# Will this change to a Trainium2 kernel pass its check?

The kernel runs 3 model parts in a row (aimv2, helium, llama1b) on the 8 cores of one Trainium2 chip. It is written with Tile and Bass and kept as a source tree under src/, which a build step joins into one file. The check builds it, runs it in the instruction-level simulator with the race detector on, and compares the outputs with a reference. The source before the change passes.

## The change

~~~diff
--- a/src/aimv2/stages.py
+++ b/src/aimv2/stages.py
@@ -5,12 +5,14 @@
 from src.common import norms, pe
 from src.helium import angles, fold
 from src.helium import loads as h_loads
+from src.llama1b import cache
 from src.llama1b import loads as l_loads
 def attention(K):
     with K.section("aimv2_attention") as (nc, A, L, W, R):
         nc.scalar.preload_act_table_set(norms.TABLES)
         loads.first(nc, A, W, K.ins, K.table)
         norms.constants(nc, A, L)
+        cache.constants(nc, A, L)
         loads.output(nc, A, W, K.ins, 0)
         K.pid = nc.sync.partition_id()
         loads.second(nc, A, W, K.ins, K.pid)
@@ -19,12 +21,13 @@
         h_loads.small(nc, A, W, K.ins)
         l_loads.small(nc, A, W, K.ins)
         loads.choice(nc, A, W, K.table, K.pid)
+        h_loads.raw("q", (0,))(nc, A, W, K.ins)
         front.run(nc, A, L, W, R)
     K.X.move(K.A["a_mixS"][:, :, :], K.A["a_mixT"][:, :], "mix", rearrange="R e (S t) -> S e R t", sizes=dict(R=8, S=8, t=64))
 def output(K):
+    K.resume("mix", h_loads.raw("q", (1,)), h_loads.raw("k"), loads.fourth)
     with K.section("helium_twice") as (nc, A, L, W, R):
         angles.twice(nc, A, L, W)
-    K.resume("mix", h_loads.raw("q"), h_loads.raw("k"))
     K.warm(12)
     with K.section("aimv2_output") as (nc, A, L, W, R):
         n = projection.residual(nc, A, L, W, R)
@@ -38,7 +41,7 @@
         L.ends(A, pe="a_wo a_mixS a_sq ones consts", act="a_xrT a_x1 a_sq a_rs eps", dve="a_xrT a_x1 a_xg a_g a_rs")
     for c in range(3):
         K.X.move(K.A[f"a_hmT{c}"][:, :, :, :], K.A[f"a_hm{c}"][:, :, :], repeat="R p k t -> S p R k t")
-    K.resume("last", loads.fourth, h_loads.raw("v"), h_loads.output(0, 1))
+    K.resume("last", h_loads.raw("v"), h_loads.output(0, 1, 2))
     with K.section("helium_fold_q") as (nc, A, L, W, R):
         fold.gains(nc, A, L, W)
         fold.chunks(nc, A, L, W, "q", range(6))
@@ -71,13 +74,14 @@
         for name in names:
             at = closing.reduce(nc, A, L, R, name)
             if c < 2:
-                s = closing.squares(nc, A, L, name, at)
-        if c < 2:
-            closing.factor(nc, A, L, R, c, s)
-        L.ends(A, pe="consts")
+                closing.squares(nc, A, L, name, at)
+        L.ends(A, pe="consts", act=f"a_ysq{c}" if c < 2 else "")
     if c < 2:
         K.X.move(K.A[f"a_yT{c}"][:, :, :, :], K.A[f"a_y{c}"][:, :, :], repeat="R p k t -> S p R k t")
-        K.X.move(K.A[f"a_yrsA{c}"][:, :, :], K.A[f"a_yrs{c}"][:, :], repeat="R p t -> S p R t")
+def factor(K, c):
+    with K.section(f"aimv2_factor{c}") as (nc, A, L, W, R):
+        closing.factor(nc, A, L, R, c, 0)
+    K.X.move(K.A[f"a_yrsA{c}"][:, :, :], K.A[f"a_yrs{c}"][:, :], repeat="R p t -> S p R t")
 def rows(K):
     K.X.settle("parts")
     for c in range(3):
--- a/src/helium/loads.py
+++ b/src/helium/loads.py
@@ -2,10 +2,10 @@
     W.load("h_g2", ins["helium_g_a"][:].rearrange("(c p k) -> p c k", c=2, k=8))
     for c, name in enumerate(("helium_cos", "helium_sin")):
         W.load("h_cs", ins[name][:, :].rearrange("(p i) e -> p i e", i=3), part=A["h_cs"][:, c, :, :], key=("h_cs", c))
-def raw(name):
+def raw(name, halves=(0, 1)):
     def load(nc, A, W, ins):
         parts = 2 if name == "q" else 1
-        for c in range(2):
+        for c in halves:
             for h in range(parts):
                 ks = slice(8 // parts * h, 8 // parts * (h + 1))
                 W.load("h_w" + name, ins["helium_w_" + name][c * 1024:(c + 1) * 1024, :].rearrange("(p k) m -> p k m", k=8)[:, ks, :],
--- a/src/helium/qkv.py
+++ b/src/helium/qkv.py
@@ -10,21 +10,27 @@
         out = A.f32(bank)[:, c * w:(c + 1) * w].rearrange("p (i r t) -> p r i t", r=8, t=16)
         last = pe.group(nc, out, ((A[name][:, k, at:at + 128], y[:, :, k, :].rearrange("p r (i t) -> p r i t", t=16)) for k in range(8)))
     return bank, L.pe.up(last)
-def run(nc, A, L, R, part):
+def first(nc, A, L, R, part):
+    cs = rope.tables(nc, A, L, R, part, rope.factors(nc, A, L, R, part))
+    bank, n = product(nc, A, L, R, part, 0)
+    L.dve.hold(nc.vector, cs)
+    d = rope.products(nc, A, L, part, bank, n, 0, 2)
+    R.free(bank, L.dve)
+    L.ends(A, pe="h_fq h_fk", dve=f"h_csT h_csr{part}")
+    return d
+def second(nc, A, L, R, part, d=0):
     w = 128 * (1 + part)
-    (kq, n0), (qv, n1) = (product(nc, A, L, R, part, first) for first in (0, 2))
-    L.dve.hold(nc.vector, rope.tables(nc, A, L, part, rope.factors(nc, A, L, R, part)))
-    d0 = rope.products(nc, A, L, part, kq, n0, 0, 2)
-    R.free(kq, L.dve)
-    d1 = rope.products(nc, A, L, part, qv, n1, 2, 3)
+    bank, n = product(nc, A, L, R, part, 2)
+    rope.sums(nc, A, L, R, part, 0, 2, d)
+    L.dve.hold(nc.vector, d)
+    d = rope.products(nc, A, L, part, bank, n, 2, 3)
     v = A[f"h_vb{part}"][:, :]
-    n = L.dve.up(nc.vector.tensor_tensor(out=v, in0=A.f32(qv)[:, w:2 * w], in1=A[f"h_rs{part}"][:, :], op=ALU.mult))
-    R.free(qv, L.dve)
-    for a, b, at in ((0, 2, d0), (2, 3, d1)):
-        rope.sums(nc, A, L, R, part, a, b, at)
+    n = L.dve.up(nc.vector.tensor_tensor(out=v, in0=A.f32(bank)[:, w:2 * w], in1=A[f"h_rs{part}"][:, :], op=ALU.mult))
+    R.free(bank, L.dve)
+    rope.sums(nc, A, L, R, part, 2, 3, d)
     L.dve.hold(nc.tensor, n)
     evac.turned(nc, A, L, R, "act", [v[:, i * 128:(i + 1) * 128] for i in range(1 + part)], consts.get(A, "ident"),
                 128, 128, A["h_v"][:, part:2 * part + 1, :], "p (i e) -> p i e", e=128)
-    L.ends(A, pe=f"a_yT{part} h_fq h_fk h_fv h_qc{part} h_vb{part} consts", act="h_qr h_v",
-           dve=f"h_csT h_rs{part} h_csr{part} h_qc{part} h_vb{part}")
+    L.ends(A, pe=f"a_yT{part} h_fq h_fv h_qc{part} h_vb{part} consts", act="h_qr h_v",
+           dve=f"h_rs{part} h_csr{part} h_qc{part} h_vb{part}")
 
--- a/src/helium/rope.py
+++ b/src/helium/rope.py
@@ -1,20 +1,24 @@
 from concourse import mybir
 from src.common import consts, evac, pe
 ALU = mybir.AluOpType
-def factors(nc, A, L, R, part):
+def factors(nc, A, L, R, part, owners=slice(0, 8)):
     w, bank = 128 * (1 + part), R.take(nc.tensor)
-    out = A.f32(bank)[:, 0:w]
-    n = L.pe.up(nc.tensor.matmul(out.rearrange("p (i r t) -> p r i t", r=8, t=16), A["row1"][:, :],
-                                 A[f"a_yrsA{part}"][:, :, :].rearrange("p r (i t) -> p r i t", t=16), start=True, stop=True))
+    view = A.f32(bank)[:, 0:w].rearrange("p (i r t) -> p r i t", r=8, t=16)
+    row = A[f"a_yrsA{part}"][:, :, :].rearrange("p r (i t) -> p r i t", t=16)
+    n = L.pe.up(nc.tensor.matmul(view[:, owners, :, :], A["row1"][:, :], row[:, owners, :, :], start=True, stop=True))
     L.pe.last(A[f"a_yrsA{part}"], A["row1"])
-    return evac.leave(nc, A, L, R, "dve", bank, n, A[f"h_rs{part}"][:, :], out)[1]
-def tables(nc, A, L, part, at, some=None):
-    L.dve.hold(nc.vector, at)
-    first, here = 128 * part, some or slice(0, 128 * (1 + part))
-    rs, w = A[f"h_rs{part}"][:, here], here.stop - here.start
-    return L.dve.up(nc.vector.tensor_tensor(
+    return bank, n
+def tables(nc, A, L, R, part, factors, here=None):
+    bank, n = factors
+    first, here = 128 * part, here or slice(0, 128 * (1 + part))
+    rs, w = A.f32(bank)[:, here], here.stop - here.start
+    L.pe.hold(nc.vector, n)
+    n = L.dve.up(nc.vector.tensor_tensor(
         out=A[f"h_csr{part}"][:, :, here], in0=A["h_csT"][:, :, first + here.start:first + here.stop],
         in1=rs.unsqueeze(1).to_broadcast((128, 2, w)), op=ALU.mult))
+    L.dve.up(nc.vector.tensor_copy(out=A[f"h_rs{part}"][:, here], in_=rs))
+    R.free(bank, L.dve)
+    return n
 def products(nc, A, L, part, bank, at, a, b):
     w = 128 * (1 + part)
     L.pe.hold(nc.vector, at)
--- a/src/helium/scout.py
+++ b/src/helium/scout.py
@@ -4,15 +4,18 @@
 ALU = mybir.AluOpType
 def project(nc, A, L, R):
     y, banks = A["a_yT0"], [R.take(nc.tensor) for _ in range(2)]
-    for bank, name, at, first, step in ((0, "h_fk", 0, 0, 1), (0, "h_fq", 0, 32, 2), (0, "h_fq", 128, 48, 2), (1, "h_fv", 0, 0, 1)):
+    def some(bank, name, at, first, step):
         out = A.f32(banks[bank])[:, first:first + 32 // step].rearrange("p (r t) -> p r t", r=2)
-        last = pe.group(nc, out, ((A[name][:, k, at:at + 128], y[:, 0:2, k, step - 1::step]) for k in range(8)))
-        if at or bank:
-            L.pe.up(last)
+        return pe.group(nc, out, ((A[name][:, k, at:at + 128], y[:, 0:2, k, step - 1::step]) for k in range(8)))
+    some(0, "h_fk", 0, 0, 1)
+    some(0, "h_fq", 0, 32, 2)
+    n = L.pe.up(some(0, "h_fq", 128, 48, 2))
+    rs = rope.factors(nc, A, L, R, 0, slice(0, 2))
+    v = L.pe.up(some(1, "h_fv", 0, 0, 1))
     L.ends(A, pe="a_yT0 h_fq h_fk h_fv")
-    return banks, (L.pe.n - 1, L.pe.n)
-def rotate(nc, A, L, R, banks, at):
-    n = rope.tables(nc, A, L, 0, rope.factors(nc, A, L, R, 0), slice(0, 32))
+    return banks, (n, v), rs
+def rotate(nc, A, L, R, banks, at, rs):
+    n = rope.tables(nc, A, L, R, 0, rs, slice(0, 32))
     L.pe.hold(nc.vector, at[0])
     L.dve.hold(nc.vector, n)
     x, cs = A.f32(banks[0]), A["h_csr0"]
@@ -24,6 +27,7 @@
         in1=cs[:, :, 1:32:2].unsqueeze(2).to_broadcast((128, 2, 2, 16)), op=ALU.mult))
     R.free(banks[0], L.dve)
     L.pe.hold(nc.vector, at[1])
+    L.dve.hold(nc.vector, n)
     v = L.dve.up(nc.vector.tensor_tensor(out=A["s_vb"][:, :], in0=A.f32(banks[1])[:, 0:32], in1=A["h_rs0"][:, 0:32], op=ALU.mult))
     R.free(banks[1], L.dve)
     bank = R.take(nc.tensor)
@@ -52,8 +56,12 @@
     lane.hold(nc.tensor, n)
     evac.product(nc, A, L, R, "dve", [(A["s_v"][:, :], A["s_pT"][:, :])], 128, 32, A["h_scout"][:, :, :].rearrange("p h t -> p (h t)"))
     L.dve.last(A["h_scout"])
+def touch(nc, A, L):
+    for name in ("h_csr0", "h_rs0", "s_qc", "s_qr", "s_vb", "s_p", "s_pT", "s_stat"):
+        t = A[name]
+        L.dve.up(nc.vector.memset(t[:, 0:1, 0:1] if len(t.shape) == 3 else t[:, 0:1], 0.0))
+        L.dve.last(t)
 def run(nc, A, L, R):
-    banks, at = project(nc, A, L, R)
-    attend(nc, A, L, R, *rotate(nc, A, L, R, banks, at))
+    attend(nc, A, L, R, *rotate(nc, A, L, R, *project(nc, A, L, R)))
     L.ends(A, pe="s_qc s_qr s_vb s_v s_p s_pT consts", act="s_v s_p s_stat", dve="s_qc s_qr s_vb s_p s_pT s_stat h_csr0 h_csT h_rs0")
 
--- a/src/helium/stages.py
+++ b/src/helium/stages.py
@@ -8,7 +8,17 @@
     K.X.move(K.A["h_scoutA"][:, :, :, :], K.A["h_scout"][:, :, :], repeat="R p h t -> S p R h t")
 def project(K, p):
     with K.section(f"helium_qkv{p}") as (nc, A, L, W, R):
-        qkv.run(nc, A, L, R, p)
+        qkv.second(nc, A, L, R, p, qkv.first(nc, A, L, R, p))
+def project_first(K):
+    with K.section("helium_kq1") as (nc, A, L, W, R):
+        qkv.first(nc, A, L, R, 1)
+        L.ends(A, pe="a_yT1", dve="h_rs1 h_qc1")
+def project_second(K):
+    with K.section("helium_qv1") as (nc, A, L, W, R):
+        qkv.second(nc, A, L, R, 1)
+def touch(K):
+    with K.section("helium_touch") as (nc, A, L, W, R):
+        scouting.touch(nc, A, L)
 def scores(K, i):
     with K.section(f"helium_scores{i}") as (nc, A, L, W, R):
         attention.exponents(nc, A, L, R, i, attention.scores(nc, A, L, R, i))
--- a/src/llama1b/stages.py
+++ b/src/llama1b/stages.py
@@ -4,9 +4,6 @@
 from src.llama1b import project as projections
 from src.llama1b import rope
 from src.llama1b import scores as scoring
-def constants(K):
-    with K.section("llama1b_constants") as (nc, A, L, W, R):
-        cache.constants(nc, A, L)
 def pairs(K, which, halves=(0, 1)):
     with K.section("llama1b_pairs") as (nc, A, L, W, R):
         for c in halves:
--- a/src/schedule.py
+++ b/src/schedule.py
@@ -12,40 +12,42 @@
                 a_plan.RECEIVED + h_plan.RECEIVED + l_plan.RECEIVED)
     with K.exchanges():
         aimv2.attention(K)
-        llama.constants(K)
         aimv2.output(K)
         aimv2.up(K, 0, ((("q", (6,)),), (("q", (7,)),), (("k", (0, 1)),)))
         aimv2.down(K, "0", (("k", (2, 3)),))
-        K.resume("parts", h_loads.output(2, 3), l_loads.weights("k", "v"))
-        aimv2.up(K, 1, ((("k", (4, 5)),), (("k", (6, 7)),), (("v", (0, 1)),)))
+        K.resume("parts", h_loads.output(3), l_loads.weights("k", "v"))
+        aimv2.up(K, 1, ((("k", (4, 5, 6)),), (("k", (7,)), ("v", (0, 1))), (("v", (2, 3, 4)),)))
         aimv2.close(K, 0)
-        aimv2.down(K, "10", (("v", (2, 3)),))
-        aimv2.down(K, "11", (("v", (4, 5, 6, 7)),))
+        aimv2.down(K, "10")
+        aimv2.factor(K, 0)
+        aimv2.down(K, "11", (("v", (5, 6, 7)),))
+        helium.touch(K)
         K.resume("parts", l_loads.weights("q"))
+        aimv2.up(K, 2, ((), (), ()))
         helium.scout(K)
         aimv2.close(K, 1)
+        aimv2.down(K, "2")
+        aimv2.factor(K, 1)
         llama.tables(K)
-        aimv2.up(K, 2, ((), (), ()))
         helium.residual(K, (0,))
         helium.answer(K)
         K.resume("last", l_loads.cache("K"), l_loads.cache("V"), l_loads.output)
-        aimv2.down(K, "2")
         helium.project(K, 0)
-        llama.gain(K)
         helium.scores(K, 0)
         helium.divide(K, 0)
-        llama.pairs(K, "K")
         helium.turn_weights(K, 0)
         helium.mix(K, 0)
+        helium.project_first(K)
+        llama.gain(K)
         helium.send(K, 0)
         llama.project(K)
-        helium.project(K, 1)
+        helium.project_second(K)
+        llama.pairs(K, "K")
         llama.keys(K, range(0, 8))
-        aimv2.close(K, 2)
         llama.place(K)
+        llama.scores(K)
         for i in (1, 2):
             helium.scores(K, i)
-        llama.scores(K)
         helium.divide(K, 1)
         helium.turn_weights(K, 1)
         llama.exponents(K)
@@ -60,6 +62,7 @@
         helium.mix(K, 2)
         helium.send(K, 2)
         llama.mix(K)
+        aimv2.close(K, 2)
         helium.residual(K, (1, 2))
         llama.output(K)
         helium.output(K, 0)
~~~

## Review

The diff rewrites project and rotate in src/helium/scout.py: the factors matmul moves ahead of the h_fv group, and a dve hold on n is added before the s_vb product. This look at the file before the change asks which waits ordered the h_csr0, h_rs0 and s_vb accesses, and which counts rotate used.

~~~text
$ cat -n src/helium/scout.py | sed -n '1,60p'
1	from concourse import mybir
2	from src.common import consts, evac, pe, softmax
3	from src.helium import rope
4	ALU = mybir.AluOpType
5	def project(nc, A, L, R):
6	    y, banks = A["a_yT0"], [R.take(nc.tensor) for _ in range(2)]
7	    for bank, name, at, first, step in ((0, "h_fk", 0, 0, 1), (0, "h_fq", 0, 32, 2), (0, "h_fq", 128, 48, 2), (1, "h_fv", 0, 0, 1)):
8	        out = A.f32(banks[bank])[:, first:first + 32 // step].rearrange("p (r t) -> p r t", r=2)
9	        last = pe.group(nc, out, ((A[name][:, k, at:at + 128], y[:, 0:2, k, step - 1::step]) for k in range(8)))
10	        if at or bank:
11	            L.pe.up(last)
12	    L.ends(A, pe="a_yT0 h_fq h_fk h_fv")
13	    return banks, (L.pe.n - 1, L.pe.n)
14	def rotate(nc, A, L, R, banks, at):
15	    n = rope.tables(nc, A, L, 0, rope.factors(nc, A, L, R, 0), slice(0, 32))
16	    L.pe.hold(nc.vector, at[0])
17	    L.dve.hold(nc.vector, n)
18	    x, cs = A.f32(banks[0]), A["h_csr0"]
19	    L.dve.up(nc.vector.tensor_tensor(out=A["s_qc"][:, :, 0:32], in0=x[:, 0:32].unsqueeze(1).to_broadcast((128, 2, 32)),
20	                                     in1=cs[:, :, 0:32], op=ALU.mult))
21	    n = L.dve.up(nc.vector.tensor_tensor(
22	        out=A["s_qc"][:, :, 32:64].rearrange("p c (h t) -> p c h t", h=2),
23	        in0=x[:, 32:64].rearrange("p (h t) -> p h t", h=2).unsqueeze(1).to_broadcast((128, 2, 2, 16)),
24	        in1=cs[:, :, 1:32:2].unsqueeze(2).to_broadcast((128, 2, 2, 16)), op=ALU.mult))
25	    R.free(banks[0], L.dve)
26	    L.pe.hold(nc.vector, at[1])
27	    v = L.dve.up(nc.vector.tensor_tensor(out=A["s_vb"][:, :], in0=A.f32(banks[1])[:, 0:32], in1=A["h_rs0"][:, 0:32], op=ALU.mult))
28	    R.free(banks[1], L.dve)
29	    bank = R.take(nc.tensor)
30	    out = A.f32(bank)[:, 0:64]
31	    L.dve.hold(nc.tensor, n)
32	    n = L.pe.up(pe.group(nc, out, ((consts.get(A, m), A["s_qc"][:, c, :]) for c, m in enumerate(("ident", "swap")))))
33	    L.dve.hold(nc.tensor, v)
34	    v = evac.turned(nc, A, L, R, "act", [A["s_vb"][:, :]], consts.get(A, "ident"), 32, 128, A["s_v"][:, :])
35	    return evac.leave(nc, A, L, R, "dve", bank, n, A["s_qr"][:, :], out), v
36	def attend(nc, A, L, R, at, v):
37	    st, p, ident = A["s_stat"], A["s_p"], consts.get(A, "ident", 32)[:, 0:32]
38	    at[0].hold(nc.tensor, at[1])
39	    bank = R.take(nc.tensor)
40	    s = A.f32(bank)[0:32, 0:32]
41	    n = L.pe.up(pe.group(nc, s, ((A["s_qr"][:, 32:64], A["s_qr"][:, 0:32]), (ident, consts.get(A, "scout", 32)))))
42	    L.pe.hold(nc.vector, n)
43	    m = softmax.peak(nc, L, s, st[:, 0:1])
44	    L.dve.last(A.banks[bank])
45	    n = softmax.exponents(nc, L, s, p[:, :], st[:, 0:1], st[:, 1:2], m)
46	    R.free(bank, L.act)
47	    L.act.hold(nc.vector, n)
48	    softmax.inverse(nc, L, st[:, 1:2], st[:, 2:3])
49	    L.dve.hold(nc.tensor, softmax.weigh(nc, L, p[:, :], st[:, 2:3]))
50	    lane, n = evac.turned(nc, A, L, R, "dve", [p[:, :]], ident, 32, 32, A["s_pT"][:, :])
51	    v[0].hold(nc.tensor, v[1])
52	    lane.hold(nc.tensor, n)
53	    evac.product(nc, A, L, R, "dve", [(A["s_v"][:, :], A["s_pT"][:, :])], 128, 32, A["h_scout"][:, :, :].rearrange("p h t -> p (h t)"))
54	    L.dve.last(A["h_scout"])
55	def run(nc, A, L, R):
56	    banks, at = project(nc, A, L, R)
57	    attend(nc, A, L, R, *rotate(nc, A, L, R, banks, at))
58	    L.ends(A, pe="s_qc s_qr s_vb s_v s_p s_pT consts", act="s_v s_p s_stat", dve="s_qc s_qr s_vb s_p s_pT s_stat h_csr0 h_csT h_rs0")
~~~

The waits before the change are lane counts: at[0] and at[1] on the pe lane, n on the dve lane, with R.take and R.free around the banks; L and R come in as parameters. This look at src/common/evac.py, whose leave the old factors called, asks how up, hold, last and R.free are used when a bank is evacuated.

~~~text
$ cat -n src/common/evac.py | sed -n '1,60p'
1	from concourse import mybir
2	from src.common import pe
3	COPY = mybir.ActivationFunctionType.Copy
4	def copy(nc, L, on, out, in_, scale=1.0):
5	    if on == "act":
6	        return L.act.up(nc.scalar.activation(out=out, in_=in_, func=COPY, scale=scale))
7	    assert scale == 1.0
8	    return L.dve.up(nc.vector.tensor_copy(out=out, in_=in_))
9	def leave(nc, A, L, R, on, bank, at, out, in_, scale=1.0):
10	    engine, lane = L.engine(nc, on)
11	    L.pe.hold(engine, at)
12	    n = copy(nc, L, on, out, in_, scale)
13	    R.free(bank, lane)
14	    return lane, n
15	def product(nc, A, L, R, on, pairs, rows, columns, out):
16	    bank = R.take(nc.tensor)
17	    psum = A.f32(bank)[0:rows, 0:columns]
18	    return leave(nc, A, L, R, on, bank, L.pe.up(pe.group(nc, psum, pairs)), out, psum)
19	def turned(nc, A, L, R, on, blocks, ident, rows, width, out, view=None, **sizes):
20	    bank = R.take(nc.tensor)
21	    psum = A.f32(bank)[0:rows, 0:len(blocks) * width]
22	    at = L.pe.up(pe.turn(nc, [psum[:, c * width:(c + 1) * width] for c in range(len(blocks))], blocks, ident))
23	    return leave(nc, A, L, R, on, bank, at, out, psum.rearrange(view, **sizes) if view else psum)
~~~

src/helium/scout.py calls L.ends, L.pe.up, hold and last, and R.take and R.free, without defining them. This grep over the whole of src/ asks where up, hold, last, ends, take, free, resume, warm, section and load are defined.

~~~text
$ grep -rnE 'def (up|hold|last|ends|take|free|resume|warm|section|load|exchanges|settle|move|touch|f32|b16|allocate|__enter__|__init__)\b' src
src/aimv2/stages.py:48:def up(K, c, folds):
src/aimv2/mlp.py:6:def up(nc, A, L, R, c, m):
src/common/kit.py:5:    def __init__(self, tc, ins, tables, received):
src/common/kit.py:14:    def exchanges(self):
src/common/kit.py:18:    def warm(self, count):
src/common/kit.py:21:    def resume(self, group, *loads):
src/common/kit.py:29:    def section(self, name):
src/common/arena.py:10:    def __init__(self, nc):
src/common/arena.py:32:    def f32(self, b):
src/common/stream.py:2:    def __init__(self, nc, A, lanes):
src/common/stream.py:8:    def load(self, name, src, part=None, key=None, queue=None):
src/common/stream.py:22:    def hold(self, engine, *keys):
src/common/lanes.py:3:    def __init__(self, home, name):
src/common/lanes.py:5:    def up(self, ins, by=1):
src/common/lanes.py:9:    def hold(self, engine, n):
src/common/lanes.py:13:    def last(self, *tensors):
src/common/lanes.py:16:    def __init__(self, tc, loads):
src/common/lanes.py:22:    def ends(self, A, **names):
src/common/lanes.py:27:    def section(self, name):
src/common/ring.py:2:    def __init__(self, A, banks):
src/common/ring.py:6:    def take(self, engine):
src/common/ring.py:18:    def free(self, bank, lane):
src/common/exchange.py:11:    def __init__(self, tc, handle):
src/common/exchange.py:17:    def move(self, out, src, group="last", **pattern):
src/common/exchange.py:23:    def settle(self, group):
src/common/pe.py:11:def warm(nc, A, L, count):
src/build.py:44:    def __init__(self, name):
src/build.py:158:def load(name):
src/llama1b/loads.py:6:    def load(nc, A, W, ins):
src/llama1b/loads.py:13:    def load(nc, A, W, ins):
src/helium/loads.py:6:    def load(nc, A, W, ins):
src/helium/loads.py:17:    def load(nc, A, W, ins):
~~~

The grep places up, hold, last and ends in src/common/lanes.py, and evac.py lines 9-14 free a bank after one copy. Hazards named: a data race on h_rs0 or h_csr0, a lost clear or wait on a lane count, memory sharing after early loads, and a blocked bank or queue. This look asks how the lanes count and when they restart.

~~~text
$ cat -n src/common/lanes.py | sed -n '1,60p'
1	from contextlib import contextmanager
2	class Lane:
3	    def __init__(self, home, name):
4	        self.home, self.sem, self.n, self.seen = home, home.tc.alloc_semaphore(name), 0, {}
5	    def up(self, ins, by=1):
6	        ins.then_inc(self.sem, by)
7	        self.n += by
8	        return self.n
9	    def hold(self, engine, n):
10	        if n > self.seen.get(engine.engine, 0):
11	            engine.wait_ge(self.sem, n)
12	            self.seen[engine.engine] = n
13	    def last(self, *tensors):
14	        self.home.done.setdefault((self.sem, self.n), []).extend(t[:] for t in tensors)
15	class Lanes:
16	    def __init__(self, tc, loads):
17	        self.tc, self.done = tc, None
18	        self.pe, self.act, self.dve, self.pool = (Lane(self, n) for n in ("pe", "act", "dve", "pool"))
19	        self.loads = [Lane(self, f"load{i}") for i in range(loads)]
20	    def engine(self, nc, on):
21	        return (nc.vector, self.dve) if on == "dve" else (nc.scalar, self.act)
22	    def ends(self, A, **names):
23	        for lane, text in names.items():
24	            if text:
25	                getattr(self, lane).last(*(A[name] for name in text.split()))
26	    @contextmanager
27	    def section(self, name):
28	        lanes = [self.pe, self.act, self.dve, self.pool, *self.loads]
29	        for lane in lanes:
30	            lane.n, lane.seen = 0, {}
31	        self.done = {}
32	        with self.tc.tile_critical(name=name, done=self.done):
33	            yield
34	            for lane in lanes:
35	                if lane.n:
36	                    self.done.setdefault((lane.sem, lane.n), [])
37	        self.done = None
~~~

src/common/lanes.py lines 9-14 skip a wait for a count already seen, and lines 29-36 restart counts in each section and pass last counts to tile_critical as done. helium.touch makes eight tiles live earlier and resume loads more tiles earlier, so this look at src/common/arena.py asks how tiles get their memory and when it is released.

~~~text
$ cat -n src/common/arena.py | sed -n '1,60p'
1	from src.common import layout
2	from src.common.dtypes import BF, F32
3	BASE = 16512
4	def width(shape, dtype):
5	    n = 2 if dtype == BF else 4
6	    for s in shape[1:]:
7	        n *= s
8	    return (n + 31) // 32 * 32
9	class Arena:
10	    def __init__(self, nc):
11	        self.nc, self.end, self.t, self.ready = nc, BASE, {}, {}
12	        self.banks = [nc.alloc_psum_tensor(f"bank{i}", (128, 512), F32) for i in range(8)]
13	    def place(self, name, shape, dtype=BF):
14	        t = self.nc.alloc_sbuf_tensor_at(name, tuple(shape), dtype, offset=self.end)
15	        self.end += width(shape, dtype)
16	        self.t[name] = t
17	        return t
18	    def plan(self, *tables):
19	        todo = {name: (shape, dtype) for table in tables for name, shape, dtype in table}
20	        for generations in layout.REGIONS:
21	            start = top = self.end
22	            for names in generations:
23	                self.end = start
24	                for name in names:
25	                    self.place(name, *todo.pop(name))
26	                top = max(top, self.end)
27	            self.end = top
28	        for name, (shape, dtype) in todo.items():
29	            self.place(name, shape, dtype)
30	    def __getitem__(self, name):
31	        return self.t[name]
32	    def f32(self, b):
33	        return self.banks[b][:, :]
34	    def bf16(self, b):
35	        return self.banks[b][:, :].bitcast(BF)
~~~

src/common/arena.py lines 13-29 place each tile at a fixed offset, the generations of one layout.REGIONS entry starting at one address, so overlaps come from src/common/layout.py. This look there asks which tiles share bytes with h_csr0, h_rs0, the s_ tiles, h_rs1, h_csr1, h_wq, h_wo and a_ysq.

~~~text
$ cat -n src/common/layout.py | sed -n '1,80p'
1	REGIONS = (
2	    (("a_x", "a_hs", "a_hT", "a_wq", "a_wk", "a_wv", "a_qT", "a_kT", "a_v", "a_mixT"),
3	     ("a_sil0", "a_sil1", "a_sil2", "a_hid0", "a_hid1", "a_hid2", "l_K2", "l_V", "l_wq", "l_wk", "l_wv")),
4	    (("a_p",), ("a_yp0", "a_yp2"), ("a_rows0", "a_rows2")),
5	    (("a_pT",), ("a_yp10", "a_yp11"), ("a_rows1",)),
6	    (("a_wo",), ("l_KT", "l_wo")),
7	    (("h_wq", "h_wk", "h_wv"),
8	     ("h_qc0", "h_vb0", "h_qc1", "h_vb1", "h_qr", "h_p0", "h_p1", "h_p2", "l_pT", "l_dg", "l_vx", "l_M", "l_kn", "l_a", "l_b")),
9	    (("l_K",), ("h_pT1", "h_pT2", "l_p")),
10	    (("a_wg", "a_wu", "a_wd"), ("l_V20", "l_V21", "l_qk", "l_v", "h_rs1", "h_csr1"), ("l_y2",)),
11	    (("a_x1", "a_xg"), ("l_yp",)),
12	    (("h_cs", "h_cs2"), ("h_rs0", "h_csr0", "s_qc", "s_qr", "s_vb", "s_v", "s_p", "s_pT", "s_stat")),
13	)
~~~

src/common/layout.py lines 7-12 put h_qc1 over h_wq, h_rs1 and h_csr1 into the generation after a_wg, a_wu and a_wd, and h_rs0, h_csr0 and all the s_ tiles into the one after h_cs and h_cs2; a_ysq and h_wo appear in no generation. This look at src/common/kit.py, found by the earlier grep, asks how sections, resume and exchanges are opened and what resume waits for.

~~~text
$ cat -n src/common/kit.py | sed -n '1,60p'
1	from contextlib import contextmanager
2	from concourse.mybir import EngineType as E
3	from src.common import arena, consts, exchange, lanes, pe, ring, stream
4	class Kit:
5	    def __init__(self, tc, ins, tables, received):
6	        self.tc, self.nc, self.ins, self.received = tc, tc.nc, ins, received
7	        self.A = arena.Arena(self.nc)
8	        self.A.plan(*tables)
9	        self.table = self.nc.inline_tensor(consts.table(), "consts")
10	        self.L = lanes.Lanes(tc, 12)
11	        self.W, self.R = stream.Stream(self.nc, self.A, self.L), ring.Ring(self.A, range(7))
12	        self.X, self.pid, self.held = None, None, None
13	    @contextmanager
14	    def exchanges(self):
15	        ordered = {E.PE, E.DVE, E.Pool, E.SP}
16	        with self.tc.manual_schedule(engines=ordered), exchange.opened(self.tc, [self.A[n][:] for n in self.received], 28) as self.X:
17	            yield
18	    def warm(self, count):
19	        with self.section("warm") as (nc, A, L, W, R):
20	            pe.warm(nc, A, L, count)
21	    def resume(self, group, *loads):
22	        self.X.settle(group)
23	        with self.section("resume") as (nc, A, L, W, R):
24	            L.pool.hold(nc.sync, L.pool.up(nc.gpsimd.memset(A["tick"][:, :], 0.0)))
25	            L.pool.last(A["tick"])
26	            for load in loads:
27	                load(nc, A, W, self.ins)
28	    @contextmanager
29	    def section(self, name):
30	        with self.L.section(name):
31	            self.W.open()
32	            self.R.open()
33	            self.A.ready.clear()
34	            yield self.nc, self.A, self.L, self.W, self.R
~~~

src/common/kit.py lines 10-11 give twelve load lanes and a ring of seven banks, line 15 keeps PE, DVE, Pool and SP in written order, and lines 22-27 settle a group before the loads. The attention section now loads h_wq too, so this look at src/common/stream.py asks how a load takes a lane and queue, and what bounds the loads of one section.

~~~text
$ cat -n src/common/stream.py | sed -n '1,40p'
1	class Stream:
2	    def __init__(self, nc, A, lanes):
3	        self.nc, self.A, self.lanes = nc, A, lanes
4	        self.at, self.ticket, self.past, self.sent, self.depth = 0, {}, set(), [], len(lanes.loads)
5	    def open(self):
6	        self.past |= set(self.ticket)
7	        self.ticket, self.sent = {}, []
8	    def load(self, name, src, part=None, key=None, queue=None):
9	        engine = queue or self.nc.sync
10	        lane = self.lanes.loads[self.at % len(self.lanes.loads)]
11	        self.at += 1
12	        if lane.n:
13	            lane.hold(engine, lane.n)
14	        if len(self.sent) >= self.depth:
15	            before, n = self.sent[-self.depth]
16	            before.hold(engine, n)
17	        dst = self.A[name][:] if part is None else part
18	        lane.up(engine.dma_start(out=dst, in_=src), 16)
19	        self.sent.append((lane, lane.n))
20	        self.ticket[key or name] = (lane, lane.n)
21	        lane.last(self.A[name])
22	    def hold(self, engine, *keys):
23	        for key in keys:
24	            assert key in self.ticket or key in self.past, key
25	            if key in self.ticket:
26	                lane, n = self.ticket[key]
27	                lane.hold(engine, n)
~~~

src/common/stream.py lines 9-21 cycle the twelve lanes and wait before a lane repeats, so more loads in a section neither overflow nor share a count. helium.touch now writes over h_cs and h_cs2 earlier, and factor reads a_ysq from another section. This grep over src/ asks who reads h_cs, h_cs2, h_csT, a_ysq and a_yrs, and what constants sets.

~~~text
$ grep -rnE 'h_cs2|"h_cs"|h_csT|h_cs |a_ysq|a_yrs|def constants|memset|iota|affine_select' src
src/aimv2/stages.py:80:        K.X.move(K.A[f"a_yrsA{c}"][:, :, :], K.A[f"a_yrs{c}"][:, :], repeat="R p t -> S p R t")
src/aimv2/close.py:23:    return L.act.up(nc.scalar.activation(out=A[f"a_ysq{c}"][:, ks, :], in_=A[f"a_y{c}"][:, ks, :], func=ACT.Square))
src/aimv2/close.py:26:    bank, sq = R.take(nc.tensor), A[f"a_ysq{c}"]
src/aimv2/close.py:29:    norms.root(nc, A, L, s, A[f"a_yrs{c}"][:, :], 1024, helium.EPS)
src/aimv2/close.py:31:    L.ends(A, pe=f"a_ysq{c} ones", act=f"a_ysq{c} a_yrs{c} eps")
src/aimv2/plan.py:21:        TENSORS += [(f"a_ysq{_c}", (128, 8, _w), BF), (f"a_yrs{_c}", (1, _w), F32),
src/aimv2/plan.py:22:                    (f"a_yT{_c}", (128, 8, 8, _w), BF), (f"a_yrsA{_c}", (1, 8, _w), F32)]
src/aimv2/plan.py:26:RECEIVED = ("a_mixS", "a_hmT0", "a_hmT1", "a_hmT2", "a_rp0", "a_rp10", "a_rp11", "a_rp2", "a_yT0", "a_yT1", "a_yrsA0", "a_yrsA1", "a_y0A")
src/common/kit.py:24:            L.pool.hold(nc.sync, L.pool.up(nc.gpsimd.memset(A["tick"][:, :], 0.0)))
src/common/layout.py:12:    (("h_cs", "h_cs2"), ("h_rs0", "h_csr0", "s_qc", "s_qr", "s_vb", "s_v", "s_p", "s_pT", "s_stat")),
src/common/norms.py:6:def constants(nc, A, L):
src/common/norms.py:8:        L.pool.up(nc.gpsimd.memset(A["eps"][:, c:c + 1], value))
src/common/norms.py:9:    L.pool.up(nc.gpsimd.memset(A["ones"][:, :], 1.0))
src/common/norms.py:10:    L.pool.up(nc.gpsimd.memset(A["zeros"][:, :], 0.0))
src/common/norms.py:11:    L.pool.up(nc.gpsimd.memset(A["row1"][:, :], 1.0))
src/llama1b/stages.py:7:def constants(K):
src/llama1b/cache.py:2:def constants(nc, A, L):
src/llama1b/cache.py:3:    L.pool.up(nc.gpsimd.memset(A["l_Q"][:, :], 0.0))
src/llama1b/cache.py:4:    L.pool.up(nc.gpsimd.memset(A["l_ones"][:, :], 1.0))
src/llama1b/cache.py:5:    L.pool.up(nc.gpsimd.memset(A["l_rp"][:, :], 0.0))
src/helium/angles.py:3:    W.hold(nc.gpsimd, ("h_cs", 0), ("h_cs", 1))
src/helium/angles.py:4:    L.pool.up(nc.gpsimd.tensor_copy(out=A["h_cs2"][:, :, :, :, :], in_=A["h_cs"][:, :, :, :].unsqueeze(4).to_broadcast((128, 2, 3, 64, 2))))
src/helium/angles.py:5:    L.pool.last(A["h_cs"], A["h_cs2"])
src/helium/angles.py:8:        evac.turned(nc, A, L, R, "act", [A["h_cs2"][:, c, i, :, :].rearrange("p e two -> p (e two)") for i in range(3)],
src/helium/angles.py:9:                    consts.get(A, "ident"), 128, 128, A["h_csT"][:, c, :].rearrange("p (t i) -> p i t", i=3), "p (i t) -> p i t", i=3)
src/helium/angles.py:10:    L.pe.last(A["h_cs2"], A["consts"])
src/helium/angles.py:11:    L.act.last(A["h_csT"])
src/helium/rope.py:8:                                 A[f"a_yrsA{part}"][:, :, :].rearrange("p r (i t) -> p r i t", t=16), start=True, stop=True))
src/helium/rope.py:9:    L.pe.last(A[f"a_yrsA{part}"], A["row1"])
src/helium/rope.py:16:        out=A[f"h_csr{part}"][:, :, here], in0=A["h_csT"][:, :, first + here.start:first + here.stop],
src/helium/plan.py:6:    ("h_cs", (128, 2, 3, 64), BF), ("h_cs2", (128, 2, 3, 64, 2), BF), ("h_csT", (128, 2, 384), BF),
src/helium/scout.py:58:    L.ends(A, pe="s_qc s_qr s_vb s_v s_p s_pT consts", act="s_v s_p s_stat", dve="s_qc s_qr s_vb s_p s_pT s_stat h_csr0 h_csT h_rs0")
src/helium/loads.py:4:        W.load("h_cs", ins[name][:, :].rearrange("(p i) e -> p i e", i=3), part=A["h_cs"][:, c, :, :], key=("h_cs", c))
src/helium/qkv.py:29:           dve=f"h_csT h_rs{part} h_csr{part} h_qc{part} h_vb{part}")
~~~

That grep shows h_cs2 read in src/helium/angles.py lines 8-10 alone, before which call of the schedule was not shown, and the constants are l_Q, l_ones and l_rp, outside every generation of layout.py. The change moves moves, settles and resumes, so this look at src/common/exchange.py, named in kit.py, asks what settle orders and whether a changed order can block.

~~~text
$ cat -n src/common/exchange.py | sed -n '1,60p'
1	from contextlib import contextmanager
2	from concourse.mybir import EngineType as E
3	from concourse.replica_groups import get_cc_xor_peer_info
4	GROUPS = [list(range(8))]
5	NODE = 128
6	def peer(core, distance):
7	    return get_cc_xor_peer_info(core, distance)
8	def engines(rank):
9	    return bin(peer(rank, rank).peer_dma_mask).count("1")
10	class Exchange:
11	    def __init__(self, tc, handle):
12	        self.tc, self.handle, self.used = tc, handle, 0
13	        self.groups, self.arms = {}, (self.slot(), [])
14	    def slot(self):
15	        self.used += 1
16	        return self.handle.sems[self.used - 1]
17	    def move(self, out, src, group="last", **pattern):
18	        arrived = self.slot()
19	        read, sources = self.groups.get(group) or self.groups.setdefault(group, (self.slot(), []))
20	        inc = self.handle.remote_dma_broadcast_einops(out, src, remote_sem=arrived, local_sem=read, **pattern)
21	        self.handle.wait_inc(arrived, inc, acquire=[out])
22	        sources.append(src)
23	    def settle(self, group):
24	        read, sources = self.groups[group]
25	        self.handle.wait_inc(read, self.tc.nc.gpsimd.remote_dma_broadcast_local_sem_inc * len(sources),
26	                             acquire_for_writing=list(sources), block_collective=True)
27	        sources.clear()
28	    def to_first(self, out, pairs):
29	        arrived, (read, sent) = self.slot(), self.arms
30	        total = sum(engines(r) * len(pairs(r)) for r in range(8))
31	        for arm in self.tc.SwitchCoreId([E.Pool], n=NODE):
32	            rank = arm.logical % 8
33	            to = peer(arm.logical, rank)
34	            for dst, src in pairs(rank):
35	                self.handle.remote_dma(dst, src, remote_sem=arrived, local_sem=read, pid=to.peer_pid,
36	                                       routing_id=to.peer_routing_id, dma_engine_mask=to.peer_dma_mask)
37	            if rank == 0:
38	                self.handle.wait_inc(arrived, total, acquire=[out])
39	        sent.append(pairs)
40	    def close(self):
41	        for group, (_, sources) in self.groups.items():
42	            if sources:
43	                self.settle(group)
44	        read, sent = self.arms
45	        for arm in self.tc.SwitchCoreId([E.Pool], n=NODE):
46	            rank = arm.logical % 8
47	            sources = [src for pairs in sent for _, src in pairs(rank)]
48	            self.handle.wait_inc(read, engines(rank) * len(sources), acquire_for_writing=sources, block_collective=True)
49	@contextmanager
50	def opened(tc, outs, count):
51	    with tc.collective(replica_groups=GROUPS, shared_outs=outs, sems=count) as handle:
52	        exchange = Exchange(tc, handle)
53	        yield exchange
54	        exchange.close()
~~~

src/common/exchange.py lines 17-27 give each move its own arrival slot and each group one sent count, so the added order alone does not mix counts of different groups. close(K, 2) moves behind llama.mix, and touch overwrites h_cs2 sooner. This grep asks where aimv2.rows, the other users of a_y and a_rows, and the angles calls stand in the schedule.

~~~text
$ grep -rnE '(aimv2|helium)\.(rows|close|residual|answer|scout|output|up|down)\(|llama\.(mix|output|tables|exponents)\(|angles\.[a-z]+\(|a_y\{|a_y2|a_rows|def (residual|answer|rows|close|scout|down)\(|closing\.' src
src/aimv2/stages.py:26:        angles.twice(nc, A, L, W)
src/aimv2/stages.py:46:        angles.turn(nc, A, L, R)
src/aimv2/stages.py:59:def down(K, name, folds=()):
src/aimv2/stages.py:68:def close(K, c):
src/aimv2/stages.py:72:            at = closing.reduce(nc, A, L, R, name)
src/aimv2/stages.py:74:                s = closing.squares(nc, A, L, name, at)
src/aimv2/stages.py:76:            closing.factor(nc, A, L, R, c, s)
src/aimv2/stages.py:79:        K.X.move(K.A[f"a_yT{c}"][:, :, :, :], K.A[f"a_y{c}"][:, :, :], repeat="R p k t -> S p R k t")
src/aimv2/stages.py:81:def rows(K):
src/aimv2/stages.py:85:            closing.rows(nc, A, L, R, c)
src/aimv2/stages.py:87:    y0, rows, (first, w) = K.A["a_y0A"], K.A[f"a_rows{c}"], config.PIECES[c]
src/aimv2/norm.py:14:def rows(nc, A, L, i, at):
src/aimv2/output.py:6:def residual(nc, A, L, W, R):
src/aimv2/mlp.py:25:def down(nc, A, L, R, name):
src/aimv2/close.py:15:    n = L.dve.up(nc.vector.tensor_tensor(out=A[f"a_y{c}"][:, ks, :], in0=out, in1=A["a_x1"][:, ks, at:at + w], op=ALU.add))
src/aimv2/close.py:17:    L.dve.last(A[f"a_y{c}"], A["a_x1"])
src/aimv2/close.py:23:    return L.act.up(nc.scalar.activation(out=A[f"a_ysq{c}"][:, ks, :], in_=A[f"a_y{c}"][:, ks, :], func=ACT.Square))
src/aimv2/close.py:32:def rows(nc, A, L, R, c):
src/aimv2/close.py:37:            last = nc.tensor.matmul(A.f32(bank)[0:w, k::8], A[f"a_y{c}"][:, k, :], consts.get(A, "ident")[:, h * 64:(h + 1) * 64],
src/aimv2/close.py:41:        evac.leave(nc, A, L, R, "dve" if h else "act", bank, at, A[f"a_rows{c}"][:, h * 512:(h + 1) * 512], A.f32(bank)[0:w, :])
src/aimv2/close.py:42:    L.ends(A, pe=f"a_y{c} consts", act=f"a_rows{c}", dve=f"a_rows{c}")
src/aimv2/plan.py:18:        (f"a_y{_c}", (128, 8, _w), BF), (f"a_rows{_c}", (_w, 1024), BF),
src/schedule.py:16:        aimv2.output(K)
src/schedule.py:17:        aimv2.up(K, 0, ((("q", (6,)),), (("q", (7,)),), (("k", (0, 1)),)))
src/schedule.py:18:        aimv2.down(K, "0", (("k", (2, 3)),))
src/schedule.py:20:        aimv2.up(K, 1, ((("k", (4, 5)),), (("k", (6, 7)),), (("v", (0, 1)),)))
src/schedule.py:21:        aimv2.close(K, 0)
src/schedule.py:22:        aimv2.down(K, "10", (("v", (2, 3)),))
src/schedule.py:23:        aimv2.down(K, "11", (("v", (4, 5, 6, 7)),))
src/schedule.py:25:        helium.scout(K)
src/schedule.py:26:        aimv2.close(K, 1)
src/schedule.py:27:        llama.tables(K)
src/schedule.py:28:        aimv2.up(K, 2, ((), (), ()))
src/schedule.py:29:        helium.residual(K, (0,))
src/schedule.py:30:        helium.answer(K)
src/schedule.py:32:        aimv2.down(K, "2")
src/schedule.py:44:        aimv2.close(K, 2)
src/schedule.py:51:        llama.exponents(K)
src/schedule.py:62:        llama.mix(K)
src/schedule.py:63:        helium.residual(K, (1, 2))
(54 lines in all)
~~~

No schedule line up to 63 calls aimv2.rows, close.py line 15 reads a_x1 before llama.output at line 64, and angles.turn stands at src/aimv2/stages.py line 46 inside output, so close(2) and touch come in order. The split qkv and factor now rely on tile_critical's done across sections with zero counts. This grep in docs asks what done promises there.

~~~text
$ grep -rnE 'tile_critical|\bdone\b' docs
(library or docs, not printed)
~~~

The docs search pointed to the critical-section part of 02-tile.md, lines 118-160: inside a section the kernel must order even accesses of one engine; with done, a tile listed under several counts is finished once all are reached, and counts start at each entry. That covers the split qkv and factor as far as their tiles are listed. Does the changed kernel pass?

## Verdict

1. Scout: the change multiplies h_csT by the PSUM factors directly and copies them to h_rs0 afterwards. Before, tables waited for that copy. On the pe lane the h_fq group is 1, factors 2, h_fv 3; holds use 2, 1, 3 (lanes.py 9-12). On dve, h_csr0 is 1, the copy 2, the two s_qc products 3 and 4; the added hold on 4 covers h_rs0 before s_vb. The factor bank is freed after the copy.
2. Within one helium.project section, qkv.second reads h_rs only after hold(d), and d follows the copy. In helium_qv1 d is 0, so done orders it: h_rs1, h_qc1, h_csr1, h_fq, h_fk and a_yT1 are listed in helium_kq1; the docs accept several counts for one tile.
3. touch overlays h_cs and h_cs2 (layout.py 12). Their readers are in angles.py; twice and turn run in aimv2.output (stages.py 26, 46), before touch.
4. factor reads a_ysq, now listed under act by close. close(2) still precedes llama.output, likely the writer of l_yp over a_x1.
5. Extra loads: stream.py 10-16 waits before a lane repeats. exchange.py 18-26 gives each move its own slot and each group its own sent count; the sets settled look unchanged.
6. Open: fold.chunks with two names, the insides of factor, rope.sums and cache.constants, and the scheduler's placing of ACT were not read in full. They likely hold. The heaviest risk, h_rs0, is closed.

Forecast: passes.

## The check

~~~text
tile_stack_aimv2_helium_llama1b.py: 47 modules, 1520 lines
Relative error of output 0 in the simulator: 3.955e-03
Relative error of output 1 in the simulator: 6.254e-03
Relative error of output 2 in the simulator: 7.598e-03
1 passed
~~~

## What the pass rests on

The check passed. The added dve hold before s_vb in src/helium/scout.py stands between the h_rs0 copy and its reader, behind an earlier dve hold on the count from tables and the two s_qc products on DVE. This grep in docs asks whether the race detector counts two DVE accesses of one section as unordered without a wait.

~~~text
$ grep -rnE '([Rr]ace detector|RaceCondition|detect_race).*(engine|DVE|order|wait)' docs
(library or docs, not printed)
~~~

The diff gave the lines of the changed file only in part. This look at the changed src/helium/scout.py asks what stands between the call of rope.tables and the s_vb product, and whether another wait of DVE there reaches the h_rs0 copy.

~~~text
$ cat -n src/helium/scout.py | sed -n '5,40p'
5	def project(nc, A, L, R):
6	    y, banks = A["a_yT0"], [R.take(nc.tensor) for _ in range(2)]
7	    def some(bank, name, at, first, step):
8	        out = A.f32(banks[bank])[:, first:first + 32 // step].rearrange("p (r t) -> p r t", r=2)
9	        return pe.group(nc, out, ((A[name][:, k, at:at + 128], y[:, 0:2, k, step - 1::step]) for k in range(8)))
10	    some(0, "h_fk", 0, 0, 1)
11	    some(0, "h_fq", 0, 32, 2)
12	    n = L.pe.up(some(0, "h_fq", 128, 48, 2))
13	    rs = rope.factors(nc, A, L, R, 0, slice(0, 2))
14	    v = L.pe.up(some(1, "h_fv", 0, 0, 1))
15	    L.ends(A, pe="a_yT0 h_fq h_fk h_fv")
16	    return banks, (n, v), rs
17	def rotate(nc, A, L, R, banks, at, rs):
18	    n = rope.tables(nc, A, L, R, 0, rs, slice(0, 32))
19	    L.pe.hold(nc.vector, at[0])
20	    L.dve.hold(nc.vector, n)
21	    x, cs = A.f32(banks[0]), A["h_csr0"]
22	    L.dve.up(nc.vector.tensor_tensor(out=A["s_qc"][:, :, 0:32], in0=x[:, 0:32].unsqueeze(1).to_broadcast((128, 2, 32)),
23	                                     in1=cs[:, :, 0:32], op=ALU.mult))
24	    n = L.dve.up(nc.vector.tensor_tensor(
25	        out=A["s_qc"][:, :, 32:64].rearrange("p c (h t) -> p c h t", h=2),
26	        in0=x[:, 32:64].rearrange("p (h t) -> p h t", h=2).unsqueeze(1).to_broadcast((128, 2, 2, 16)),
27	        in1=cs[:, :, 1:32:2].unsqueeze(2).to_broadcast((128, 2, 2, 16)), op=ALU.mult))
28	    R.free(banks[0], L.dve)
29	    L.pe.hold(nc.vector, at[1])
30	    L.dve.hold(nc.vector, n)
31	    v = L.dve.up(nc.vector.tensor_tensor(out=A["s_vb"][:, :], in0=A.f32(banks[1])[:, 0:32], in1=A["h_rs0"][:, 0:32], op=ALU.mult))
32	    R.free(banks[1], L.dve)
33	    bank = R.take(nc.tensor)
34	    out = A.f32(bank)[:, 0:64]
35	    L.dve.hold(nc.tensor, n)
36	    n = L.pe.up(pe.group(nc, out, ((consts.get(A, m), A["s_qc"][:, c, :]) for c, m in enumerate(("ident", "swap")))))
37	    L.dve.hold(nc.tensor, v)
38	    v = evac.turned(nc, A, L, R, "act", [A["s_vb"][:, :]], consts.get(A, "ident"), 32, 128, A["s_v"][:, :])
39	    return evac.leave(nc, A, L, R, "dve", bank, n, A["s_qr"][:, :], out), v
40	def attend(nc, A, L, R, at, v):
~~~

The docs search showed a rule on PSUM banks between two engines and a Pool line on an unwaited pair, but nothing on two DVE accesses in one section. Lines 18-31 show the holds on dve 1 and on n before s_vb. Does the check fail when the hold on n at line 30 goes?

Line 30 of src/helium/scout.py waits for dve count 4, which covers the h_rs0 copy of rope.tables, count 2. The s_vb product on line 31 reads h_rs0. Without line 30 the last dve count that DVE waits for is 1, the h_csr0 product, and line 29 waits for the PE group of h_fv, which says nothing of the copy. Tile adds no waits between the instructions of one section, so the copy and its reader on DVE stay unordered, and the race detector should report a data race on h_rs0.

~~~diff
--- a/src/helium/scout.py
+++ b/src/helium/scout.py
@@ -27,7 +27,6 @@
         in1=cs[:, :, 1:32:2].unsqueeze(2).to_broadcast((128, 2, 2, 16)), op=ALU.mult))
     R.free(banks[0], L.dve)
     L.pe.hold(nc.vector, at[1])
-    L.dve.hold(nc.vector, n)
     v = L.dve.up(nc.vector.tensor_tensor(out=A["s_vb"][:, :], in0=A.f32(banks[1])[:, 0:32], in1=A["h_rs0"][:, 0:32], op=ALU.mult))
     R.free(banks[1], L.dve)
     bank = R.take(nc.tensor)
~~~

The build passes; in the simulator the race detector stops the run with a RaceCondition on h_rs0, between the DVE copy of rope.tables and the s_vb product on line 31 of src/helium/scout.py.

~~~text
tile_stack_aimv2_helium_llama1b.py: 47 modules, 1519 lines
E   concourse.bass_interp.WorkerRaceCondition: Worker process crashed during simulation: 1 (exit code 1), 2 (exit code 1), 3 (exit code 1), 8 (exit code 1)
E   Worker 1 raised bass_rust.RaceCondition: Single-core race (core 0)
E   READ(timed_kernel/h_rs0_164) without proper synchronization with prior op WRITE(timed_kernel/h_rs0_164) which is DVE instruction #109, but this READ is only synchronized with DVE instructions through #108.
E   Prior Instruction I-1419 : DVE TensorCopy out=[dt.float32@timed_kernel/h_rs0_164_set:[[128, 128], [1, 32]]] in=[dt.float32@bank2_set:[[512, 128], [1, 32]]]  update:S[dve]++1 layer=timed_kernel
E   Current Instruction I-1424 : DVE TensorTensor wait:S[act]>=44 out=[dt.bfloat16@timed_kernel/s_vb_168_set:[[32, 128], [1, 32]]] in=[dt.float32@bank1_set:[[512, 128], [1, 32]], dt.float32@timed_kernel/h_rs0_164_set:[[128, 128], [1, 32]]] op=AluOpType.mult  update:S[dve]++1 layer=timed_kernel
E   Prior WRITE AP: PhysicalAccessPattern(ap=[[128, 128], [1, 32]], offset=0, dtype=dt.float32, dynamic_ap_info=None, memref='timed_kernel/h_rs0_164', memsetref='timed_kernel/h_rs0_164_set', shape_register=None, bass_ap=None)
E   Current READ AP: PhysicalAccessPattern(ap=[[128, 128], [1, 32]], offset=0, dtype=dt.float32, dynamic_ap_info=None, memref='timed_kernel/h_rs0_164', memsetref='timed_kernel/h_rs0_164_set', shape_register=None, bass_ap=None)
E   Shadow view of prior WRITE:795
E   Shadow view of current READ:795
E   Prior Instruction Traceback:
E     File "test_sim_stack_aimv2_helium_llama1b.py", line 1161, in test_tile_stack_aimv2_helium_llama1b
E       _rtest()
E     File "test_sim_stack_aimv2_helium_llama1b.py", line 867, in test_tile_stack_aimv2_helium_llama1b
E       _ret = tile_stack_aimv2_helium_llama1b_kernel(tc, ins, outs)
E     File "src/main.py:14, in tile_stack_aimv2_helium_llama1b_kernel
E       schedule__run(tc, ins, outs)
E     File "src/schedule.py:27, in schedule__run
E       helium_stages__scout(K)
E     File "src/helium/stages.py:7, in helium_stages__scout
E       helium_scout__run(nc, A, L, R)
E     File "src/helium/scout.py:64, in helium_scout__run
E       helium_scout__attend(nc, A, L, R, *helium_scout__rotate(nc, A, L, R, *helium_scout__project(nc, A, L, R)))
E     File "src/helium/scout.py:18, in helium_scout__rotate
E       n = helium_rope__tables(nc, A, L, R, 0, rs, slice(0, 32))
E     File "src/helium/rope.py:19, in helium_rope__tables
E       L.dve.up(nc.vector.tensor_copy(out=A[f"h_rs{part}"][:, here], in_=rs))
E   Current Instruction Traceback:
E     File "test_sim_stack_aimv2_helium_llama1b.py", line 1161, in test_tile_stack_aimv2_helium_llama1b
E       _rtest()
E     File "test_sim_stack_aimv2_helium_llama1b.py", line 867, in test_tile_stack_aimv2_helium_llama1b
E       _ret = tile_stack_aimv2_helium_llama1b_kernel(tc, ins, outs)
E     File "src/main.py:14, in tile_stack_aimv2_helium_llama1b_kernel
E       schedule__run(tc, ins, outs)
E     File "src/schedule.py:27, in schedule__run
E       helium_stages__scout(K)
E     File "src/helium/stages.py:7, in helium_stages__scout
E       helium_scout__run(nc, A, L, R)
E     File "src/helium/scout.py:64, in helium_scout__run
E       helium_scout__attend(nc, A, L, R, *helium_scout__rotate(nc, A, L, R, *helium_scout__project(nc, A, L, R)))
E     File "src/helium/scout.py:30, in helium_scout__rotate
E       v = L.dve.up(nc.vector.tensor_tensor(out=A["s_vb"][:, :], in0=A.f32(banks[1])[:, 0:32], in1=A["h_rs0"][:, 0:32], op=helium_scout__ALU.mult))
E   caused by RuntimeError: in instruction I-1424: OpDebugInfo(OpDebugInfoData { op_name: None, tensorizer_id: None, filename: Some("tile_stack_aimv2_helium_llama1b.py"), lineno: Some(1096), bass_funcname: Some("helium_scout__rotate"), kernel_name: Some("test_tile_stack_aimv2_helium_llama1b:timed_kernel"), 
E   (The other workers' errors are in this exception's `raised`, and on stderr.)
1 failed
~~~

## Why

In the changed src/helium/rope.py, tables multiplies h_csT by the PSUM factors into h_csr0 (dve count 1), then copies the factors to h_rs0 (count 2), and returns 1. In rotate of src/helium/scout.py, line 30 makes DVE wait for count 4, the second s_qc product, before line 31 reads h_rs0 for s_vb. With that wait alone removed, worker 1 raised RaceCondition: the read was synchronized with DVE only through #108, while the copy was #109. The runs do not isolate what keeps the split qkv sections, factor, touch or the moved loads in order. In these runs the s_vb read of h_rs0 held where DVE had already waited for a dve count at or past the copy's, and raced where its latest dve wait was for the count just before the copy's.

Read before the verdict: src/helium/scout.py:1-60, src/common/evac.py:1-60, src/common/lanes.py:1-60, src/common/arena.py:1-60, src/common/layout.py:1-80, src/common/kit.py:1-60, src/common/stream.py:1-40, src/common/exchange.py:1-60.
